# Will this change to a Trainium2 kernel pass its check?

The kernel runs 4 model parts in a row (moonenc, mixerb, ret350, qwenmoe) on the 8 cores of one Trainium2 chip. It is written with Tile and Bass and kept as a source tree under src/, which a build step joins into one file. The check builds it, runs it in the instruction-level simulator with the race detector on, and compares the outputs with a reference. The source before the change passes.

## The change

~~~diff
--- a/src/qwenmoe/attention.py
+++ b/src/qwenmoe/attention.py
@@ -1,44 +1,71 @@
 from src.common import vectors
 from src.common.base import ACT, ALU, AX, BF16, F32
 from src.qwenmoe.config import HEADS, TOKENS
-BLOCKS = ((0, 0), (1, 0), (1, 1))
-def scores(k, h):
-    nc, qT, kT = k.nc, k.buf("qw.qT"), k.buf("qw.kT")
-    rows = slice(64 * h, 64 * (h + 1))
-    ps = k.bank(3 + h, (128, 2, TOKENS), F32)
-    for j in range(2):
-        n, own = 128 * (j + 1), slice(128 * j, 128 * (j + 1))
+TURNS = ((0, 0), (1, 0), (1, 1))
+TILES = [(h, j) for h in range(HEADS) for j in range(2)]
+NAMES = ("scored", "topped", "lit", "scaled", "turned", "copied0", "copied1", "mixed", "out")
+class Attention:
+    def __init__(self, k):
+        self.k, self.nc = k, k.nc
+        self.qT, self.kT, self.v, self.top, self.sum, self.p, self.pT, self.mixT = (k.buf("qw." + n) for n in ("qT", "kT", "v", "max", "sum", "p", "pT", "mixT"))
+        self.ident, self.mask = k.buf("ident"), k.buf("qw.mask")
+        self.scores, self.flat, self.out = ([k.bank(b + h, s, d) for h in range(HEADS)] for b, s, d in ((3, (128, 2, TOKENS), F32), (5, (128, 3, 128), BF16), (0, (128, TOKENS), F32)))
+        self.sem = {n: k.signal("qwen_" + n) for n in NAMES}
+    def done(self):
+        lists = {
+            ("scored", 4): [self.qT, self.kT, self.mask],
+            ("topped", 4): self.scores,
+            ("lit", 4): [*self.scores, self.top],
+            ("scaled", 4): [self.p, self.sum],
+            ("turned", 2): [self.p, self.ident],
+            ("copied0", 1): [self.flat[0], self.pT],
+            ("copied1", 1): [self.flat[1], self.pT],
+            ("mixed", 2): [self.v, self.pT],
+            ("out", 2): [*self.out, self.mixT, self.k.buf("columns")],
+        }
+        return {(self.sem[n], count): [t[:] for t in tiles] for (n, count), tiles in lists.items()}
+    def score(self, i, h, j):
+        nc, ps, n, own = self.nc, self.scores[h], 128 * (j + 1), slice(128 * j, 128 * (j + 1))
+        rows = slice(64 * h, 64 * (h + 1))
         for s in range(2):
-            nc.tensor.matmul(ps[:, j, 0:n], lhsT=qT[rows, s, own], rhs=kT[rows, s, 0:n], start=s == 0, stop=False, skip_group_check=True)
-        nc.tensor.matmul(ps[:, j, own], lhsT=k.buf("ident")[:], rhs=k.buf("qw.mask")[:], start=False, stop=True, skip_group_check=True)
-        nc.vector.tensor_reduce(k.buf("qw.max")[:, h, j : j + 1], ps[:, j, 0:n], axis=AX.X, op=ALU.max, negate=True)
-    return ps
-def weights(k, h, ps):
-    nc, p, total = k.nc, k.buf("qw.p"), k.buf("qw.sum")
-    for j in range(2):
-        n = 128 * (j + 1)
-        nc.scalar.activation(p[:, h, j, 0:n], ps[:, j, 0:n], ACT.Exp, bias=k.buf("qw.max")[:, h, j : j + 1], accum_out=total[:, h, j : j + 1])
-    nc.vector.reciprocal(total[:, h, :], total[:, h, :])
-    for j in range(2):
-        n = 128 * (j + 1)
-        nc.vector.tensor_scalar(p[:, h, j, 0:n], p[:, h, j, 0:n], total[:, h, j : j + 1], None, op0=ALU.mult)
-def mixed(k, h):
-    nc, p, pT, v = k.nc, k.buf("qw.p"), k.buf("qw.pT"), k.buf("qw.v")
-    ps = k.bank(5 + h, (128, 3, 128), BF16)
-    for b, (j, i) in enumerate(BLOCKS):
-        nc.tensor.transpose(ps[:, b, :], p[:, h, j, 128 * i : 128 * (i + 1)], k.buf("ident")[:])
-    nc.vector.tensor_copy(pT[:, h], ps[:])
-    out = k.bank(h, (128, TOKENS), F32)
-    cols = slice(128 * h, 128 * (h + 1))
-    nc.tensor.matmul(out[:], lhsT=v[:, 0, cols], rhs=pT[:, h, 0:2].rearrange("p b t -> p (b t)"), start=True, stop=False, skip_group_check=True)
-    nc.tensor.matmul(out[:, 128:], lhsT=v[:, 1, cols], rhs=pT[:, h, 2], start=False, stop=True, skip_group_check=True)
-    nc.scalar.activation(k.buf("qw.mixT")[:, h], out[:], ACT.Identity, bias=vectors.columns(k, "qwenmoe_b_v")[:, h : h + 1])
+            nc.tensor.matmul(ps[:, j, 0:n], lhsT=self.qT[rows, s, own], rhs=self.kT[rows, s, 0:n], start=s == 0, stop=False, skip_group_check=True)
+        nc.tensor.matmul(ps[:, j, own], lhsT=self.ident[:], rhs=self.mask[:], start=False, stop=True, skip_group_check=True).then_inc(self.sem["scored"], 1)
+        nc.vector.wait_ge(self.sem["scored"], i + 1)
+        nc.vector.tensor_reduce(self.top[:, h, j : j + 1], ps[:, j, 0:n], axis=AX.X, op=ALU.max, negate=True).then_inc(self.sem["topped"], 1)
+        nc.scalar.wait_ge(self.sem["topped"], i + 1)
+        nc.scalar.activation(self.p[:, h, j, 0:n], ps[:, j, 0:n], ACT.Exp, bias=self.top[:, h, j : j + 1], accum_out=self.sum[:, h, j : j + 1]).then_inc(self.sem["lit"], 1)
+    def scale(self, h):
+        nc = self.nc
+        nc.vector.wait_ge(self.sem["lit"], 2 * (h + 1))
+        nc.vector.reciprocal(self.sum[:, h, :], self.sum[:, h, :])
+        for j in range(2):
+            p = self.p[:, h, j, 0 : 128 * (j + 1)]
+            nc.vector.tensor_scalar(p, p, self.sum[:, h, j : j + 1], None, op0=ALU.mult).then_inc(self.sem["scaled"], 1)
+    def turn(self, h):
+        nc = self.nc
+        nc.tensor.wait_ge(self.sem["scaled"], 2 * (h + 1))
+        for b, (j, i) in enumerate(TURNS):
+            last = nc.tensor.transpose(self.flat[h][:, b, :], self.p[:, h, j, 128 * i : 128 * (i + 1)], self.ident[:])
+        last.then_inc(self.sem["turned"], 1)
+        engine, copy = ((nc.scalar, nc.scalar.copy), (nc.vector, nc.vector.tensor_copy))[h]
+        engine.wait_ge(self.sem["turned"], h + 1)
+        copy(self.pT[:, h], self.flat[h][:]).then_inc(self.sem[f"copied{h}"], 1)
+    def mix(self, h):
+        nc, out, cols = self.nc, self.out[h], slice(128 * h, 128 * (h + 1))
+        nc.tensor.wait_ge(self.sem[f"copied{h}"], 1)
+        nc.tensor.matmul(out[:], lhsT=self.v[:, 0, cols], rhs=self.pT[:, h, 0:2].rearrange("p b t -> p (b t)"), start=True, stop=False, skip_group_check=True)
+        nc.tensor.matmul(out[:, 128:], lhsT=self.v[:, 1, cols], rhs=self.pT[:, h, 2], start=False, stop=True, skip_group_check=True).then_inc(self.sem["mixed"], 1)
+        nc.scalar.wait_ge(self.sem["mixed"], h + 1)
+        bias = vectors.columns(self.k, "qwenmoe_b_v")[:, h : h + 1]
+        nc.scalar.activation(self.mixT[:, h], out[:], ACT.Identity, bias=bias).then_inc(self.sem["out"], 1)
 def emit(k):
-    ps = [scores(k, h) for h in range(HEADS)]
-    for h in range(HEADS):
-        weights(k, h, ps[h])
-    for h in range(HEADS):
-        mixed(k, h)
+    a = Attention(k)
+    with k.tc.tile_critical(name="qwen_attention", done=a.done()):
+        for i, (h, j) in enumerate(TILES):
+            a.score(i, h, j)
+        for step in (a.scale, a.turn, a.mix):
+            for h in range(HEADS):
+                step(h)
     flat = lambda n: k.buf(n)[:].rearrange("p h t -> p (h t)")
     k.exchange.gather(k.buf("qw.mixall")[:].rearrange("p r h t -> p r (h t)"), flat("qw.mixT"), "R p f -> S p R f")
 
--- a/src/ret350/retention.py
+++ b/src/ret350/retention.py
@@ -1,28 +1,39 @@
 from src.common.base import ALU, F32
 from src.common.kernel import LOG_EXP
-from src.common.matmul import accumulate
 from src.ret350.config import BLOCKS, HALF, KSCALE, TOKENS
+ORDER = (2, 3, 0, 1)
+OUT = ((2, ORDER[:2]), (3, ORDER[:2]), (0, ORDER), (1, ORDER))
+NAMES = ("fed", "faded", "mixed", "measured", "copied")
+def halves(t):
+    return t.rearrange("p (m u h) -> p u m h", u=2, h=2)
 def emit(k):
     nc = k.nc
-    qT, kT, v, pT, mix, stats = (k.buf("rt." + n) for n in ("qT", "kT", "v", "pT", "mix", "stats"))
-    parts = lambda t: t.rearrange("p (m u h) -> p u m h", u=2, h=2)
-    for u in (2, 3, 0, 1):
-        ps, fade = k.bank(u, (128, TOKENS), F32), k.buf("rt.fade")[:, u % 2, :]
-        own = slice(u, None, BLOCKS)
-        if u >= 2:
-            accumulate(nc, ps[:], [(kT[:, s, own], qT[:, s, :]) for s in range(2)])
-            nc.vector.scalar_tensor_tensor(pT[:, u, :], ps[:], KSCALE, fade, op0=ALU.mult, op1=ALU.mult)
-        else:
-            half = ps[:, 0 : TOKENS // 2]
-            accumulate(nc, half, [(kT[:, s, own], parts(qT[:, s, :])[:, 0]) for s in range(2)])
-            nc.vector.scalar_tensor_tensor(parts(pT[:, u, :])[:, 0], half.rearrange("p (m h) -> p m h", h=2), KSCALE, parts(fade)[:, 1], op0=ALU.mult, op1=ALU.mult)
+    qT, kT, v, pT, mix, stats, fade = (k.buf("rt." + n) for n in ("qT", "kT", "v", "pT", "mix", "stats", "fade"))
+    scores = {u: k.bank(u, (128, TOKENS), F32) for u in ORDER}
+    out = [k.bank(4 + u, (128, HALF), F32) for u in range(BLOCKS)]
+    fed, faded, mixed, measured, copied = (k.signal("ret_" + n) for n in NAMES)
+    done = {(fed, BLOCKS): [qT, kT], (faded, BLOCKS): [fade, *scores.values()], (mixed, BLOCKS): [pT, v], (measured, BLOCKS): [stats, *out], (copied, BLOCKS): [mix, *out]}
+    with k.tc.tile_critical(name="retention", done={key: [t[:] for t in tiles] for key, tiles in done.items()}):
+        for i, u in enumerate(ORDER):
+            for s in range(2):
+                q = qT[:, s, :] if u >= 2 else halves(qT[:, s, :])[:, 0]
+                ps = scores[u][:] if u >= 2 else scores[u][:, 0 : TOKENS // 2]
+                last = nc.tensor.matmul(ps, lhsT=kT[:, s, u::BLOCKS], rhs=q, start=s == 0, stop=s == 1)
+            last.then_inc(fed, 1)
+            nc.vector.wait_ge(fed, i + 1)
+            table = fade[:, u % 2, :]
+            args = (pT[:, u, :], ps, table) if u >= 2 else (halves(pT[:, u, :])[:, 0], ps.rearrange("p (m h) -> p m h", h=2), halves(table)[:, 1])
+            nc.vector.scalar_tensor_tensor(args[0], args[1], KSCALE, args[2], op0=ALU.mult, op1=ALU.mult).then_inc(faded, 1)
+        for i, (block, seen) in enumerate(OUT):
+            nc.tensor.wait_ge(faded, len(seen))
+            for n, u in enumerate(seen):
+                last = nc.tensor.matmul(out[block][:], lhsT=pT[:, u, block::BLOCKS], rhs=v[:, u, :], start=n == 0, stop=n == len(seen) - 1)
+            last.then_inc(mixed, 1)
+            nc.vector.wait_ge(mixed, i + 1)
+            nc.vector.bn_stats(stats[:, block, :], out[block][:]).then_inc(measured, 1)
+            nc.scalar.wait_ge(measured, i + 1)
+            nc.scalar.copy(mix[:, block, :], out[block][:]).then_inc(copied, 1)
     k.table(LOG_EXP)
-    for b, seen in ((1, (2, 3)), (0, (2, 3, 0, 1))):
-        ps = k.bank(4 + b, (128, 2, HALF), F32)
-        for h in range(2):
-            accumulate(nc, ps[:, h, :], [(pT[:, u, 2 * b + h :: BLOCKS], v[:, u, :]) for u in seen])
-            nc.vector.bn_stats(stats[:, 2 * b + h, :], ps[:, h, :])
-        nc.scalar.copy(mix[:, 2 * b : 2 * b + 2, :], ps[:])
     k.exchange.scatter(k.buf("rt.statsall")[:], stats[:], "R (S a) u c -> S (u a) R c")
     k.exchange.scatter(k.buf("rt.mixall")[:], mix[:], "R (S a) u c -> S (u a) R c")
     k.warm(14, 3)
~~~

## Review

The diff moves both attention bodies into tile_critical blocks with semaphores from k.signal, tiles from k.buf and banks from k.bank. Where are bank, buf and signal defined, and which other places in src use tile_critical or signals?

~~~text
$ grep -rnE 'tile_critical|def (bank|buf|signal|table|columns)\b|\.signal\(|\.bank\(|alloc_semaphore' src
src/qwenmoe/start.py:6:        ps = k.bank(7, (128, 2, 128), BF16)
src/qwenmoe/attention.py:8:    ps = k.bank(3 + h, (128, 2, TOKENS), F32)
src/qwenmoe/attention.py:27:    ps = k.bank(5 + h, (128, 3, 128), BF16)
src/qwenmoe/attention.py:31:    out = k.bank(h, (128, TOKENS), F32)
src/qwenmoe/out_proj.py:9:        ps = k.bank(2 + u, (128, COLS), F32)
src/qwenmoe/qkv.py:9:        ps = k.bank(j, (128, 2, TOKENS), F32)
src/qwenmoe/qkv.py:22:    ps, cols = k.bank(2, (128, 2, COLS), F32), slice(2 * COLS, 3 * COLS)
src/mixerb/channel_mlp.py:10:    ps = k.bank(4, (128, CC, ROWS), F32)
src/mixerb/channel_norm.py:15:    px = k.bank(6, (128, CC, ROWS), F32)
src/mixerb/channel_norm.py:18:    ps = k.bank(7, (128, KC, ROWS), BF16)
src/mixerb/token_mix.py:11:    ps = k.bank(0, (128, TC, PER_CORE), F32)
src/mixerb/token_mix.py:22:        ps = k.bank(1 + g, (ROWS, 4, PER_CORE), F32)
src/ret350/start.py:6:        ps = k.bank(7 - i, (128, 4, 128), BF16)
src/ret350/mlp.py:17:    ps = k.bank(4, shape, F32)
src/ret350/gate.py:16:        ps = k.bank(4 + h, (128, 4, ROWS), F32)
src/ret350/out_proj.py:6:    ps = k.bank(0, (128, KC, ROWS), F32)
src/ret350/retention.py:10:        ps, fade = k.bank(u, (128, TOKENS), F32), k.buf("rt.fade")[:, u % 2, :]
src/ret350/retention.py:21:        ps = k.bank(4 + b, (128, 2, HALF), F32)
src/ret350/qkvg.py:9:        banks = [k.bank(2 * j + s, (128, TOKENS), F32) for s in range(2)]
src/ret350/qkvg.py:17:        ps = k.bank(4 + u, (128, 2 * HALF), F32)
src/common/arena.py:53:    def bank(self, first, shape, dtype):
src/common/stream.py:35:        self.ring = [tc.alloc_semaphore(f"stream{i}") for i in range(RING)]
src/common/stream.py:48:        with self.tc.tile_critical(name="load_" + names[0].replace(".", "_"), done={(sem, DMA_INC * len(todo)): [self.arena.get(n)[:] for n in names]}) as section:
src/common/mlp.py:19:    banks = [k.bank(BANKS[g], (128, part.stop - part.start, rows), F32) for g, part in enumerate(parts)]
src/common/mlp.py:20:    fed, summed, lit, over = (k.signal("mlp_" + n) for n in ("fed", "summed", "lit", "over"))
src/common/mlp.py:26:    with k.tc.tile_critical(name="mlp", done=done):
src/common/signals.py:6:            self.known[name] = self.tc.alloc_semaphore(name)
src/common/hand_over.py:4:    ps = k.bank(bank, (rows, chunks, 128), BF16)
src/common/vectors.py:27:    ps = k.bank(bank, (128, COUNT), BF16)
src/common/vectors.py:30:def columns(k, name):
src/common/norms.py:22:    ps = k.bank(bank, (128, n), F32)
src/common/kernel.py:11:    def buf(self, name):
src/common/kernel.py:13:    def bank(self, first, shape, dtype):
src/common/kernel.py:14:        return self.arena.bank(first, shape, dtype)
src/common/kernel.py:15:    def table(self, name):
src/common/kernel.py:18:        zeros, ps = self.buf("zeros"), self.bank(bank, (128, 512), F32)
src/moonenc/norm.py:9:    ps = k.bank(7, (KP, KC, ROWS), BF16)
src/moonenc/mlp.py:13:    y = k.bank(5, (ROWS, WIDTH), F32)
src/moonenc/attention.py:12:        self.sets = [k.bank(2 * i, (128, 2, 512), F32) for i in range(3)]
src/moonenc/attention.py:13:        self.flat, self.mix = k.bank(6, (128, 128), BF16), k.bank(7, (128, BLOCKS, VPAD), F32)
(46 lines in all)
~~~

Banks come from src/common/arena.py line 53, signals from src/common/signals.py line 6, and mlp, stream and likely moonenc attention use critical sections. How does arena.py place buffers and banks, and does a bank's tile fill whole PSUM banks?

~~~text
$ cat -n src/common/arena.py | sed -n '1,70p'
1	from dataclasses import dataclass
2	from src.common.base import PSUM, nbytes
3	SBUF_BYTES = 205 * 1024
4	BANK_BYTES = 2048
5	BANKS = 8
6	ALIGN = 64
7	@dataclass(frozen=True)
8	class Buf:
9	    name: str
10	    shape: tuple
11	    dtype: object
12	    first: str
13	    last: str
14	    @property
15	    def size(self):
16	        n = nbytes(self.dtype)
17	        for d in self.shape[1:]:
18	            n *= d
19	        return -(-n // ALIGN) * ALIGN
20	def solve(bufs, stages):
21	    at = {s: i for i, s in enumerate(stages)}
22	    placed, offsets = [], {}
23	    for b in sorted(bufs, key=lambda b: (-b.size, at[b.first])):
24	        assert b.name not in offsets and at[b.first] <= at[b.last], b
25	        taken = sorted((o, o + p.size) for o, p in placed if at[p.first] <= at[b.last] and at[b.first] <= at[p.last])
26	        offset = 0
27	        for low, high in taken:
28	            if offset + b.size <= low:
29	                break
30	            offset = max(offset, high)
31	        placed.append((offset, b))
32	        offsets[b.name] = offset
33	    return offsets, max(o + p.size for o, p in placed)
34	class Arena:
35	    def __init__(self, tc, stack, bufs, stages):
36	        self.bufs = {b.name: b for b in bufs}
37	        self.stages = stages
38	        self.offsets, self.used = solve(bufs, stages)
39	        assert self.used <= SBUF_BYTES, f"the plan needs {self.used} of {SBUF_BYTES} bytes"
40	        self.sbuf = stack.enter_context(tc.tile_pool(name="arena", bufs=1))
41	        self.psum = stack.enter_context(tc.tile_pool(name="banks", bufs=1, space=PSUM))
42	        self.stage = stages[0]
43	        self.live, self.count = {}, 0
44	    def enter(self, stage):
45	        self.stage = stage
46	    def get(self, name):
47	        b, at = self.bufs[name], self.stages.index
48	        assert at(b.first) <= at(self.stage) <= at(b.last), f"{name} used in {self.stage}, planned {b.first}..{b.last}"
49	        if name not in self.live:
50	            tag = name.replace(".", "_")
51	            self.live[name] = self.sbuf.tile(list(b.shape), b.dtype, name=tag, tag=tag, offset=self.offsets[name])
52	        return self.live[name]
53	    def bank(self, first, shape, dtype):
54	        self.count += 1
55	        tag = f"bank{first}_{self.count}"
56	        return self.psum.tile(list(shape), dtype, name=tag, tag=tag, offset=first * BANK_BYTES)
~~~

The first result put signal caching at src/common/signals.py line 6 and table at src/common/kernel.py line 15. How do signals work?

~~~text
$ grep -rnE '.*' src/common/signals.py
1:class Signals:
2:    def __init__(self, tc):
3:        self.tc, self.known = tc, {}
4:    def __call__(self, name):
5:        if name not in self.known:
6:            self.known[name] = self.tc.alloc_semaphore(name)
7:        return self.known[name]
~~~

The lines show that arena.bank allocates at bank number times 2048 and that signals are cached by name, so a stage run twice would get the same semaphores. Does schedule.py, or another place in src, run these stages once, and where do the rt. and qw. buffers live?

~~~text
$ grep -rnE 'qw\.(qT|kT|v|max|sum|p|pT|mixT|mask|mixall)"|rt\.(qT|kT|v|pT|mix|stats|fade)"|"ident"|"columns"|^(HEADS|TOKENS|BLOCKS|HALF|KSCALE).*|Stage\(|attention\.emit|retention|qwenmoe import' src
src/qwenmoe/config.py:1:TOKENS, ROWS, BLOCKS = 256, 32, 2
src/qwenmoe/config.py:3:HEADS, HEAD = 2, 128
src/qwenmoe/start.py:10:                nc.tensor.transpose(ps[rows, c, :], k.buf("qw.tables")[:, i, c, :], k.buf("ident")[:])
src/qwenmoe/start.py:14:    out = k.buf("qw.mask")
src/qwenmoe/plan.py:17:        Buf("qw.mask", (128, 128), BF16, "rt.mlp", "qw.attn"),
src/qwenmoe/plan.py:26:        Buf("qw.qT", (128, 2, TOKENS), BF16, "qw.qkv", "qw.attn"),
src/qwenmoe/plan.py:27:        Buf("qw.kT", (128, 2, TOKENS), BF16, "qw.qkv", "qw.attn"),
src/qwenmoe/plan.py:28:        Buf("qw.v", (128, 2, COLS), BF16, "qw.qkv", "qw.attn"),
src/qwenmoe/plan.py:29:        Buf("qw.max", (128, HEADS, 2), F32, "qw.attn", "qw.attn"),
src/qwenmoe/plan.py:30:        Buf("qw.sum", (128, HEADS, 2), F32, "qw.attn", "qw.attn"),
src/qwenmoe/plan.py:31:        Buf("qw.p", (128, HEADS, 2, TOKENS), BF16, "qw.attn", "qw.attn"),
src/qwenmoe/plan.py:32:        Buf("qw.pT", (128, HEADS, 3, 128), BF16, "qw.attn", "qw.attn"),
src/qwenmoe/plan.py:33:        Buf("qw.mixT", (128, HEADS, TOKENS), BF16, "qw.attn", "qw.out"),
src/qwenmoe/plan.py:34:        Buf("qw.mixall", (128, CORES, HEADS, TOKENS), BF16, "rt.core", "qw.out"),
src/qwenmoe/attention.py:4:BLOCKS = ((0, 0), (1, 0), (1, 1))
src/qwenmoe/attention.py:6:    nc, qT, kT = k.nc, k.buf("qw.qT"), k.buf("qw.kT")
src/qwenmoe/attention.py:13:        nc.tensor.matmul(ps[:, j, own], lhsT=k.buf("ident")[:], rhs=k.buf("qw.mask")[:], start=False, stop=True, skip_group_check=True)
src/qwenmoe/attention.py:14:        nc.vector.tensor_reduce(k.buf("qw.max")[:, h, j : j + 1], ps[:, j, 0:n], axis=AX.X, op=ALU.max, negate=True)
src/qwenmoe/attention.py:17:    nc, p, total = k.nc, k.buf("qw.p"), k.buf("qw.sum")
src/qwenmoe/attention.py:20:        nc.scalar.activation(p[:, h, j, 0:n], ps[:, j, 0:n], ACT.Exp, bias=k.buf("qw.max")[:, h, j : j + 1], accum_out=total[:, h, j : j + 1])
src/qwenmoe/attention.py:26:    nc, p, pT, v = k.nc, k.buf("qw.p"), k.buf("qw.pT"), k.buf("qw.v")
src/qwenmoe/attention.py:29:        nc.tensor.transpose(ps[:, b, :], p[:, h, j, 128 * i : 128 * (i + 1)], k.buf("ident")[:])
src/qwenmoe/attention.py:35:    nc.scalar.activation(k.buf("qw.mixT")[:, h], out[:], ACT.Identity, bias=vectors.columns(k, "qwenmoe_b_v")[:, h : h + 1])
src/qwenmoe/attention.py:43:    k.exchange.gather(k.buf("qw.mixall")[:].rearrange("p r h t -> p r (h t)"), flat("qw.mixT"), "R p f -> S p R f")
src/qwenmoe/out_proj.py:7:    nc, mix, y, every = k.nc, k.buf("qw.mixall"), k.buf("qw.y"), k.buf("qw.yall")
src/qwenmoe/qkv.py:25:    nc.scalar.copy(k.buf("qw.v")[:], ps[:])
src/mixerb/config.py:1:TOKENS, WIDTH, Y = 640, 768, 416
src/mixerb/channel_norm.py:19:    strided(nc, ps, hn, k.buf("ident"), KC)
src/schedule.py:9:from src.qwenmoe import attention as qwen_attention, norm as qwen_norm, out_proj as qwen_out, plan as qwen_plan, qkv as qwen_qkv, start as qwen_start
src/schedule.py:10:from src.ret350 import gate, mlp as ret_mlp, norm as ret_norm, out_proj as ret_out, plan as ret_plan, qkvg, retention, start as ret_start
src/schedule.py:56:        for s, f in (("qkv", qkv.emit), ("attn", attention.emit), ("out", out_proj.emit), ("mlp", mlp.emit)):
src/schedule.py:68:    out["rt.core"] = [lambda: retention.emit(k), lambda: send(1), lambda: meet("qw.hT", "qw.xcols", "qw.mixall", "qw.yall", also=[every[2]], more=1)]
src/schedule.py:73:    out["qw.attn"] = [lambda: store(0, 0, 5), lambda: store(1, 0, 5), lambda: store(2, 128, 4), lambda: qwen_attention.emit(k)]
src/ret350/config.py:1:TOKENS, FIRST, ROWS, BLOCKS = 512, 128, 64, 4
src/ret350/config.py:4:HEADS, DK, DV, HALF = 4, 256, 512, 256
src/ret350/config.py:10:KSCALE = 0.0625
src/ret350/start.py:8:            nc.tensor.transpose(ps[:, c, :], k.buf("rt.tables")[:, i, c, :], k.buf("ident")[:])
src/ret350/start.py:17:    nc, gap, out = k.nc, k.buf("rt.gap"), k.buf("rt.fade")
src/ret350/gate.py:15:        nc.vector.tensor_scalar(diag[:, h, :], k.buf("ident")[0:ROWS, 0:ROWS], r[:, h : h + 1], 0.5, op0=ALU.mult, op1=ALU.mult)
src/ret350/plan.py:25:        Buf("rt.fade", (128, 2, TOKENS), F32, "m1.attn", "rt.core"),
(63 lines in all)
~~~

The list shows rt.core and qw.attn emitted at src/schedule.py lines 68 and 73, with store and send calls near them; qw.p and qw.pT live in qw.attn alone. What runs before and after both stages, and can anything else raise these counts?

~~~text
$ cat -n src/schedule.py | sed -n '26,98p'
26	    every = [nc.dram_tensor(f"y{i}all", [CORES, rows, n], BF16)[:, :, :] for i, (rows, n) in enumerate(((80, 416), (80, 768), (64, 1024)))]
27	    meet = lambda *names, also=(), more=0: k.exchange.meet([*(k.buf(n)[:] for n in names), *also], len(names) + len(also) + more)
28	    send = lambda i: rank0.send(k, every[i], k.buf(f"y{i}")[:], every[i])
29	    store = lambda i, first, blocks: rank0.store_rows(k, outs[i], every[i], k.buf(f"y{i}")[:], first, blocks)
30	    def setup():
31	        k.table(LOG_EXP)
32	        moon_start.load_rows(k)
33	        consts.make(k)
34	        meet("m0.all", "m0.mix")
35	        moon_start.pads(k)
36	    def late_setup():
37	        mixer_start.load_rows(k)
38	        vectors.make(k, 5)
39	        ret_start.tables(k)
40	        mixer_start.reorder(k)
41	    def ret_fold():
42	        for _ in fold(k, k.buf("rt.w"), k.buf("rt.raw"), vectors.columns(k, "ret350_g_a"), 6, 2, [k.buf("rt.fold")[:]]):
43	            pass
44	    def qwen_fold():
45	        work = [k.buf("qw.fold")[:, i] for i in range(2)]
46	        for _ in fold(k, k.buf("qw.w"), k.buf("qw.raw"), vectors.columns(k, "qwenmoe_g_a"), 8, 8, work):
47	            pass
48	    def ret_mlp_and_fold():
49	        ps = ret_mlp.emit(k)
50	        qwen_start.mask(k)
51	        qwen_fold()
52	        ret_mlp.finish(k, ps)
53	        qwen_start.tables(k)
54	    out = {"setup": [setup]}
55	    for i in range(2):
56	        for s, f in (("qkv", qkv.emit), ("attn", attention.emit), ("out", out_proj.emit), ("mlp", mlp.emit)):
57	            out[f"m{i}.{s}"] = [lambda f=f, i=i: f(k, i)]
58	    out["m0.qkv"] += [lambda: moon_start.tables(k), lambda: ret_start.gaps(k), lambda: consts.make_late(k)]
59	    out["m0.attn"] += [lambda: meet("m1.all", "m1.mix")]
60	    out["m1.qkv"] += [late_setup]
61	    out["m1.attn"] += [lambda: ret_start.fade(k), lambda: meet("mx.hch", "mx.tmall", also=[every[0]])]
62	    out["mx.norm"] = [lambda: norm.emit(k)]
63	    out["mx.tok"] = [lambda: token_mix.emit(k), lambda: send(0), lambda: meet("rt.hT", "rt.sgall", "rt.statsall", "rt.mixall", also=[every[1]])]
64	    out["mx.cnorm"] = [lambda: channel_norm.emit(k)]
65	    out["mx.chan"] = [lambda: channel_mlp.emit(k)]
66	    out["rt.norm"] = [lambda: ret_norm.emit(k), ret_fold]
67	    out["rt.qkvg"] = [lambda: qkvg.emit(k), lambda: hand_over.tokens_first(k, k.buf("y1")[:], k.buf("y1T")[:], 6, nc.scalar.copy)]
68	    out["rt.core"] = [lambda: retention.emit(k), lambda: send(1), lambda: meet("qw.hT", "qw.xcols", "qw.mixall", "qw.yall", also=[every[2]], more=1)]
69	    out["rt.out"] = [lambda: gate.emit(k), lambda: ret_out.emit(k)]
70	    out["rt.mlp"] = [ret_mlp_and_fold]
71	    out["qw.norm"] = [lambda: qwen_norm.emit(k)]
72	    out["qw.qkv"] = [lambda: hand_over.tokens_first(k, k.buf("y2")[:], k.buf("y2T")[:], 3, nc.scalar.copy), lambda: qwen_qkv.emit(k), lambda: qwen_norm.residual(k), lambda: send(2)]
73	    out["qw.attn"] = [lambda: store(0, 0, 5), lambda: store(1, 0, 5), lambda: store(2, 128, 4), lambda: qwen_attention.emit(k)]
74	    out["qw.out"] = [lambda: qwen_out.emit(k), lambda: qwen_out.store(k)]
75	    return out
76	def run(tc, stack, ins, outs):
77	    arena = Arena(tc, stack, all_bufs(), STAGES)
78	    groups = moon_plan.groups(ins) + [Group("m0.attn", vectors.loads(ins))] + mixer_plan.groups(ins) + ret_plan.groups(ins, qwen_plan.groups(ins))
79	    k = Kernel(tc, ins, outs, arena, Stream(tc, arena, groups))
80	    todo = steps(k, ins, outs)
81	    stack.enter_context(tc.manual_schedule(engines=ORDERED))
82	    for stage in STAGES:
83	        arena.enter(stage)
84	        with tc.nc.named_scope(stage):
85	            for step in todo.get(stage, ()):
86	                step()
87	            k.stream.pump(stage)
88	    k.exchange.leave()
~~~

Lines 63 to 82 show both stages listed once, under manual_schedule with engines ORDERED, and meet and store calls around them. What do the docs say of tile_critical and of order inside one engine?

~~~text
$ grep -rnE 'tile_critical|same[- ]engine|class .*Critical|read.after.write|pipelin.*(hazard|order|drain)|in-order|back-to-back' docs
(library or docs, not printed)
~~~

The Tile page, 02-tile.md line 118, says that Tile adds no waits between the instructions of a section's body, even inside one engine, and 02-vector-engine.md lines 313 to 355 concern consecutive VectorE instructions. Is the reciprocal of qw.sum, read next as a per-partition scalar by tensor_scalar in scale, safe with no semaphore?

~~~text
$ cat -n docs/trainium-docs/engines/02-vector-engine.md | sed -n '309,368p'
(library or docs, not printed)
~~~

Line 325 of 02-vector-engine.md reports, for trn2 with relaxed ordering (the default there) and two VectorE operations in a row that have no semaphore between them, stale reads of a [P,1] tensor_reduce statistic that the second takes as its per-partition scalar; scale in the diff has no wait after its reciprocal. Does the race detector in lib/concourse order or report two accesses from one engine?

~~~text
$ grep -rnE 'same[-_ ]engine|program order|in.order.*engine|engine.*in.order|race.detector|same_engine' lib/concourse
(library or docs, not printed)
~~~

Those lines name the detector but do not show its rule for one engine. The class form in the diff matches src/moonenc/attention.py. Which waits do the existing passing sections put between two dependent VectorE operations?

~~~text
$ grep -rnE 'wait_ge|then_inc|reciprocal|tile_critical|drain|nc\.vector|self\.sem|done' src/moonenc/attention.py
14:        self.sem = {n: k.signal("attn_" + n) for n in NAMES}
15:    def done(self):
17:        out = {(self.sem[n], BLOCKS): [t[:] for t in tiles] for n, tiles in lists.items()}
18:        return out | {(self.sem["mixed"], 1): [self.pT[:], self.v[:], self.mix[:]]}
21:            engine.wait_ge(self.sem[name], count)
30:        last.then_inc(self.sem["scored"], 1)
31:        self.wait(nc.vector, "scored", j + 1)
32:        nc.vector.tensor_reduce(self.qk[:, j, 0, HEAD:VPAD], s[:, :, 0:HALF], axis=AX.XY, op=ALU.max, negate=True).then_inc(self.sem["topped"], 1)
37:        heads.twice(nc, self.flat[:], self.qk[:, j, 0, :], self.ident).then_inc(self.sem["turned"], 1)
38:        self.wait(nc.vector, "turned", j + 1)
39:        nc.vector.tensor_copy(self.qmT[:, self.own(j)], self.flat[:]).then_inc(self.sem["copied"], 1)
50:        last.then_inc(self.sem["fed"], 1)
53:        nc.scalar.activation(self.pT[:, j, 384:TOKENS], ps[:, 1, 0:256], ACT.Exp, scale=SCALE).then_inc(self.sem["lit"], 1)
59:            last.then_inc(self.sem["mixed"], 1)
69:    with k.tc.tile_critical(name="attention", done=a.done()):
73:    nc.vector.reciprocal(r[:], a.mix[:, :, HEAD])
74:    nc.vector.tensor_tensor(mine[:], a.mix[:, :, 0:HEAD], r[:].unsqueeze(2).to_broadcast([128, BLOCKS, HEAD]), op=ALU.mult)
~~~

The moonenc lines show waits between engines, and its reciprocal at line 73 stands after the section opened at line 69, where Tile can add waits. What does the Tile page, 02-tile.md line 118 onward, promise inside the body?

~~~text
$ cat -n docs/trainium-docs/programming-models/02-tile.md | sed -n '116,172p'
(library or docs, not printed)
~~~

The Tile page puts order inside the body on the kernel even on one engine. Hence sum's reciprocal stays unguarded; does a documentation line say whether the detector reports it, or strict ordering excuses it?

~~~text
$ grep -rnE '([Rr]ace detector|detect_race|CoreSim|[Ss]imulator).{0,260}(one engine|same engine|same-engine|program order|own engine|[Ss]trict|relaxed|DVE|Vector|stale)' docs
(library or docs, not printed)
~~~

Those lines do not show whether the detector reports such a pair; 02-psum.md line 189 is among them, on colliding accesses of two engines to one PSUM bank. The stub race_detector.pyi remains. Which pairs on one engine or in one PSUM bank does it order or report?

~~~text
$ grep -rnE 'engine|PSUM|psum|bank|order|held|pipeline' lib/concourse/race_detector.pyi
(library or docs, not printed)
~~~

The stub, lines 45 to 48, describes PsumBankConflict; one of its two cases is unordered accesses by two engines to the same PSUM bank inside one quadrant of 32 partitions, where a read counts too and the bytes need not overlap. Both j halves of one head share a bank in score, so that likely fires as well; a rule for a dependent pair on VectorE was not shown. Does the check confirm a data race?

## Verdict

1. The change puts both attention cores into tile_critical sections with done. Order within the body, even on one engine, is left to the kernel.
2. PSUM placement: arena.py line 56 puts a bank at its number times 2048. A qwen score tile is 2 x 256 x 4 = 2048 bytes, so j=0 and j=1 of one head share bank 3 + h.
3. After scored reaches 1, VectorE reduces j=0 while TensorE goes on to j=1 in that bank with no wait; ScalarE's Exp of j=0 is likewise unordered with TensorE's j=1 and with the VectorE reduction of j=1. The detector stub, lines 45 to 48, describes that collision. That collision likely fires.
4. In scale, reciprocal writes qw.sum and tensor_scalar reads it as a scalar on VectorE with no semaphore. Tile likely added that wait before; now nothing does. Whether the detector reports such a pair stayed open.
5. Retention gives each score and output block its own bank, and measured orders VectorE before ScalarE, so no such collision opens there.
6. Counts: each semaphore is raised by one engine, stages are listed once in schedule.py, and waits follow earlier increments, so no deadlock shows. The done entries name the last users. The semaphore limit stayed unread.
7. Steps 3 and 4 weigh most: unordered accesses, a data race.

Forecast: data race.

## The check

~~~text
tile_stack_moonenc_mixerb_ret350_qwenmoe.py: 51 modules, 1414 lines
E   concourse.bass_interp.WorkerRaceCondition: Worker process crashed during simulation: 1 (exit code 1), 2 (exit code 1), 3 (exit code 1), 4 (exit code 1), 5 (exit code 1), 6 (exit code 1), 7 (exit code 1), 8 (exit code 1)
E   Worker 1 raised bass_rust.PsumBankConflict: PSUM bank conflict (core 0): DVE READ(bank3_99_3573) and the earlier PE WRITE(bank3_99_3573) both use PSUM bank 3, partitions 0-31, and nothing orders them: the earlier instruction is PE instruction #2210 and engine DVE is only synchronized with PE instructions through #2207. Two engines may not access one 2048-byte PSUM bank within the same 32-partition quadrant at the same time, reads included and whether or not their bytes overlap (here partitions 0-127 on PE and 0-127 on DVE): the bank is one single-ported RAM per partition and the hardware does not arbitrate. On trn2 the NEFF runs to completion and NRT reports TRAINIUM_NC_ERROR_TYPE_PSUM_COLLISION (NRT_EXEC_COMPLETED_WITH_ERR, code 1004), a colliding read can return corrupted data and a colliding Activation or DVE write is mostly dropped; measured for every pairing of a PE write, an Activation read or write and a DVE read or write in one block, clean across quadrants and across banks. Order the two with a semaphore wait, or put them on different banks. (neuron-cc's scheduler fences
E   Prior Instruction I-3590 :  PE Matmult out=[dt.float32@bank3_99_3573_set+384:[[512, 128], [1, 128]]] in=[dt.bfloat16@qw_mask_2790_set:[[128, 128], [1, 128]], dt.bfloat16@ident_119_set:[[128, 128], [1, 128]]] start_tensor_calc=False stop_tensor_calc=True tile_size=(128, 128) tile_position=(0, 0)  update:S[qwen_scored]++1 layer=timed_kernel/qw.attn
E   Current Instruction I-3585 : DVE TensorReduce wait:S[PE_88]>=688 out=[dt.float32@qw_max_3568_set:[[4, 128], [1, 1]]] in=[dt.float32@bank3_99_3573_set:[[512, 128], [1, 128]]] op=AluOpType.max axis=AxisListType.X negate=True  update:S[qwen_topped]++1 layer=timed_kernel/qw.attn
E   Prior WRITE AP: PhysicalAccessPattern(ap=[[512, 128], [1, 128]], offset=384, dtype=dt.float32, dynamic_ap_info=None, memref='bank3_99_3573', memsetref='bank3_99_3573_set', shape_register=None, bass_ap=None)
E   Current READ AP: PhysicalAccessPattern(ap=[[512, 128], [1, 128]], offset=0, dtype=dt.float32, dynamic_ap_info=None, memref='bank3_99_3573', memsetref='bank3_99_3573_set', shape_register=None, bass_ap=None)
E   Prior Instruction Traceback:
E     File "test_sim_stack_moonenc_mixerb_ret350_qwenmoe.py", line 1161, in test_tile_stack_moonenc_mixerb_ret350_qwenmoe
E       _rtest()
E     File "test_sim_stack_moonenc_mixerb_ret350_qwenmoe.py", line 867, in test_tile_stack_moonenc_mixerb_ret350_qwenmoe
E       _ret = tile_stack_moonenc_mixerb_ret350_qwenmoe_kernel(tc, ins, outs)
E     File "src/main.py:8, in tile_stack_moonenc_mixerb_ret350_qwenmoe_kernel
E       schedule__run(tc, stack, {name: whole(t) for name, t in ins.items()}, [whole(t) for t in outs])
E     File "src/schedule.py:86, in schedule__run
E       step()
E     File "src/schedule.py:73, in <lambda>
E       out["qw.attn"] = [lambda: store(0, 0, 5), lambda: store(1, 0, 5), lambda: store(2, 128, 4), lambda: qwenmoe_attention__emit(k)]
E     File "src/qwenmoe/attention.py:65, in qwenmoe_attention__emit
E       a.score(i, h, j)
E     File "src/qwenmoe/attention.py:32, in score
E       nc.tensor.matmul(ps[:, j, own], lhsT=self.ident[:], rhs=self.mask[:], start=False, stop=True, skip_group_check=True).then_inc(self.sem["scored"], 1)
E   Current Instruction Traceback:
E     File "test_sim_stack_moonenc_mixerb_ret350_qwenmoe.py", line 1161, in test_tile_stack_moonenc_mixerb_ret350_qwenmoe
E       _rtest()
E     File "test_sim_stack_moonenc_mixerb_ret350_qwenmoe.py", line 867, in test_tile_stack_moonenc_mixerb_ret350_qwenmoe
E       _ret = tile_stack_moonenc_mixerb_ret350_qwenmoe_kernel(tc, ins, outs)
E     File "src/main.py:8, in tile_stack_moonenc_mixerb_ret350_qwenmoe_kernel
E       schedule__run(tc, stack, {name: whole(t) for name, t in ins.items()}, [whole(t) for t in outs])
E     File "src/schedule.py:86, in schedule__run
E       step()
E     File "src/schedule.py:73, in <lambda>
E       out["qw.attn"] = [lambda: store(0, 0, 5), lambda: store(1, 0, 5), lambda: store(2, 128, 4), lambda: qwenmoe_attention__emit(k)]
E     File "src/qwenmoe/attention.py:65, in qwenmoe_attention__emit
E       a.score(i, h, j)
E     File "src/qwenmoe/attention.py:34, in score
E       nc.vector.tensor_reduce(self.top[:, h, j : j + 1], ps[:, j, 0:n], axis=common_base__AX.X, op=common_base__ALU.max, negate=True).then_inc(self.sem["topped"], 1)
E   (The other workers' errors are in this exception's `raised`, and on stderr.)
1 failed
~~~

## Finding the cause

The check confirmed the data race: a PSUM bank conflict in bank 3 between the VectorE reduction of j=0 and the TensorE mask matmul of j=1. The bank list named src/common/mlp.py as another critical section. How does it place banks, and does it guard dependent operations on one engine?

~~~text
$ cat -n src/common/mlp.py | sed -n '1,60p'
1	from dataclasses import dataclass
2	from src.common.base import ACT, ALU, F32
3	BANKS = (0, 1, 2, 3)
4	@dataclass
5	class Mlp:
6	    hT: object
7	    up: object
8	    pairs: object
9	    hidT: object
10	    down: object
11	    out: object
12	    groups: list
13	    bias: object = None
14	    wide: object = None
15	def emit(k, m):
16	    nc, (_, chunks, rows) = k.nc, m.hidT.shape
17	    per_bank = 512 // rows
18	    parts = [slice(a, min(a + per_bank, chunks)) for a in range(0, chunks, per_bank)]
19	    banks = [k.bank(BANKS[g], (128, part.stop - part.start, rows), F32) for g, part in enumerate(parts)]
20	    fed, summed, lit, over = (k.signal("mlp_" + n) for n in ("fed", "summed", "lit", "over"))
21	    n = len(parts)
22	    done = {(fed, n): [m.hT[:], m.up[:]], (lit, n): [b[:] for b in banks], (over, 1): [m.hidT[:], m.down[:], m.out[:]]}
23	    if m.bias is not None:
24	        done[(summed, n)] = [k.buf("columns")[:]]
25	        done[(lit, n)].append(m.wide[:])
26	    with k.tc.tile_critical(name="mlp", done=done):
27	        for g, (part, ps) in enumerate(zip(parts, banks)):
28	            for c in range(part.start, part.stop):
29	                last = _group(nc, ps[:, c - part.start, :], m.pairs(c))
30	            last.then_inc(fed, 1)
31	            _light(nc, m, g, part, ps, fed, summed, lit)
32	        ready = 0
33	        for out, operands in m.groups:
34	            for c in range(chunks):
35	                if c // per_bank >= ready:
36	                    ready += 1
37	                    nc.tensor.wait_ge(lit, ready)
38	                lhsT, rhs = operands(c)
39	                last = nc.tensor.matmul(out, lhsT=lhsT, rhs=rhs, start=c == 0, stop=c == chunks - 1, skip_group_check=True)
40	        last.then_inc(over, 1)
41	def _group(nc, out, pairs):
42	    for i, (lhsT, rhs) in enumerate(pairs):
43	        last = nc.tensor.matmul(out, lhsT=lhsT, rhs=rhs, start=i == 0, stop=i == len(pairs) - 1)
44	    return last
45	def _light(nc, m, g, part, ps, fed, summed, lit):
46	    src = ps[:]
47	    if m.bias is None:
48	        nc.scalar.wait_ge(fed, g + 1)
49	    else:
50	        src = m.wide[:, g % 2, 0 : part.stop - part.start, :]
51	        nc.vector.wait_ge(fed, g + 1)
52	        if g >= 2:
53	            nc.vector.wait_ge(lit, g - 1)
54	        nc.vector.tensor_tensor(src, ps[:], m.bias[:, part].unsqueeze(2).to_broadcast(list(ps.shape)), op=ALU.add).then_inc(summed, 1)
55	        nc.scalar.wait_ge(summed, g + 1)
56	    nc.scalar.activation(m.hidT[:, part, :], src, ACT.Gelu_apprx_tanh).then_inc(lit, 1)
57	def transposed(w, hidT, out):
58	    def group(c):
59	        cols = slice(128 * c, 128 * (c + 1))
60	        return out[:, c, :], lambda m: (w[:, m, cols], hidT[:, m, :])
~~~

The mlp section gives each part its own bank, and its waits are all between engines, so the lines do not settle order on one engine. Where else does src take banks 2 and 7 around qw.attn, and what do warm and hand_over pass as bank?

~~~text
$ grep -rnE '\.warm\(|def warm|def tokens_first|hand_over\.[a-z_]+\(|bank\(2|bank\(7|bank\(bank|self\.bank\(|vectors\.make' src
src/qwenmoe/norm.py:14:    k.warm(12, 7)
src/qwenmoe/start.py:6:        ps = k.bank(7, (128, 2, 128), BF16)
src/qwenmoe/out_proj.py:9:        ps = k.bank(2 + u, (128, COLS), F32)
src/qwenmoe/qkv.py:22:    ps, cols = k.bank(2, (128, 2, COLS), F32), slice(2 * COLS, 3 * COLS)
src/mixerb/norm.py:17:    k.warm(18, 3)
src/mixerb/channel_norm.py:18:    ps = k.bank(7, (128, KC, ROWS), BF16)
src/mixerb/token_mix.py:27:    k.warm(28, 3)
src/schedule.py:38:        vectors.make(k, 5)
src/schedule.py:67:    out["rt.qkvg"] = [lambda: qkvg.emit(k), lambda: hand_over.tokens_first(k, k.buf("y1")[:], k.buf("y1T")[:], 6, nc.scalar.copy)]
src/schedule.py:72:    out["qw.qkv"] = [lambda: hand_over.tokens_first(k, k.buf("y2")[:], k.buf("y2T")[:], 3, nc.scalar.copy), lambda: qwen_qkv.emit(k), lambda: qwen_norm.residual(k), lambda: send(2)]
src/ret350/norm.py:16:    k.warm(16, 7)
src/ret350/start.py:6:        ps = k.bank(7 - i, (128, 4, 128), BF16)
src/ret350/mlp.py:12:    k.warm(4, 7)
src/ret350/mlp.py:15:    k.warm(4, 7)
src/ret350/retention.py:39:    k.warm(14, 3)
src/ret350/qkvg.py:9:        banks = [k.bank(2 * j + s, (128, TOKENS), F32) for s in range(2)]
src/common/hand_over.py:2:def tokens_first(k, out, yT, bank, copy):
src/common/hand_over.py:4:    ps = k.bank(bank, (rows, chunks, 128), BF16)
src/common/vectors.py:27:    ps = k.bank(bank, (128, COUNT), BF16)
src/common/norms.py:22:    ps = k.bank(bank, (128, n), F32)
src/common/kernel.py:17:    def warm(self, n, bank):
src/common/kernel.py:18:        zeros, ps = self.buf("zeros"), self.bank(bank, (128, 512), F32)
src/moonenc/norm.py:8:    k.warm(warm, 3)
src/moonenc/norm.py:9:    ps = k.bank(7, (KP, KC, ROWS), BF16)
src/moonenc/attention.py:12:        self.sets = [k.bank(2 * i, (128, 2, 512), F32) for i in range(3)]
src/moonenc/attention.py:13:        self.flat, self.mix = k.bank(6, (128, 128), BF16), k.bank(7, (128, BLOCKS, VPAD), F32)
src/moonenc/attention.py:76:    k.warm(14, 5)
src/moonenc/out_proj.py:8:    ps = k.bank(7, (KP, KC, ROWS), BF16)
src/moonenc/qkv.py:17:    k.warm(18, 5)
~~~

The second hazard is the reciprocal of qw.sum read next by tensor_scalar in scale, still undecided for the simulator. What do the library's lines on RaceCondition or engine completion say of a dependent pair on one engine?

~~~text
$ grep -rnE 'RaceCondition|own engine|one engine|same engine|earlier instruction|back.to.back' lib/concourse/race_detector.pyi
(library or docs, not printed)
~~~

Banks 2 and 7 appear in qw.norm's warm, qwenmoe start, qkv and out_proj, and not beside the section's tiles; the stub's lines on RaceCondition state no rule for a dependent pair on VectorE. Do the documentation lines on semaphores or reads after writes say that the simulator reports such a pair?

~~~text
$ grep -rnE '(RAW|read-after-write|RaceCondition|accum_out|stale).{0,200}(semaphore|race|detector|simulator)' docs
(library or docs, not printed)
~~~

Those lines do not say whether the simulator reports the pair. The lit increment hangs on an activation with accum_out. Does bass.py return the instruction that writes accum_out, so that lit also covers sum?

~~~text
$ grep -rnE 'accum_out|ReadAccumulator|read_accum|ActivationReadAcc' lib/concourse/bass.py
(library or docs, not printed)
~~~

The lines in bass.py up to 1226 cover custom operations and do not show the activation. Where does the activation call stand in lib/concourse?

~~~text
$ grep -rnE 'def activation\(|def reciprocal\(|acc_flags|accumulator_read|read_accumulator|AccumRead|ACTIVATION_READ' lib/concourse
(library or docs, not printed)
~~~

The activation stub stands in bass_core_rust.pyi at line 489. What does its text say of accum_out and of the instruction that is returned, which decides whether lit shows that sum is written?

~~~text
$ cat -n lib/concourse/bass_core_rust.pyi | sed -n '485,535p'
(library or docs, not printed)
~~~

The activation stub shows a single returned instruction with accum_out as an operand, which does not contradict lit covering sum. The named fault is the shared bank; the reciprocal still has no wait before tensor_scalar. Does a bank per (h, j), with a wait behind each reciprocal, clear the check?

PsumBankConflict in qw.attn names a VectorE TensorReduce reading bank3_99 at offset 0 and the TensorE mask matmul at offset 384 in the same bank. In Attention.__init__ of src/qwenmoe/attention.py one score tile per head holds both j halves in one 2048-byte bank. In score, TensorE raises scored for j=0 and runs on into j=1 without waiting, while VectorE, released by scored, reduces j=0; only instructions through #2207 are ordered, and the mask matmul is #2210. The move into tile_critical set it off, since Tile adds no waits between the body's instructions. The same loss left scale's reciprocal of qw.sum unguarded before tensor_scalar reads it on VectorE; whether the detector reports that pair was not seen.

~~~diff
--- a/src/qwenmoe/attention.py
+++ b/src/qwenmoe/attention.py
@@ -3,19 +3,21 @@
 from src.qwenmoe.config import HEADS, TOKENS
 TURNS = ((0, 0), (1, 0), (1, 1))
 TILES = [(h, j) for h in range(HEADS) for j in range(2)]
-NAMES = ("scored", "topped", "lit", "scaled", "turned", "copied0", "copied1", "mixed", "out")
+NAMES = ("scored", "topped", "lit", "inverted", "scaled", "turned", "copied0", "copied1", "mixed", "out")
 class Attention:
     def __init__(self, k):
         self.k, self.nc = k, k.nc
         self.qT, self.kT, self.v, self.top, self.sum, self.p, self.pT, self.mixT = (k.buf("qw." + n) for n in ("qT", "kT", "v", "max", "sum", "p", "pT", "mixT"))
         self.ident, self.mask = k.buf("ident"), k.buf("qw.mask")
-        self.scores, self.flat, self.out = ([k.bank(b + h, s, d) for h in range(HEADS)] for b, s, d in ((3, (128, 2, TOKENS), F32), (5, (128, 3, 128), BF16), (0, (128, TOKENS), F32)))
+        self.scores = [k.bank(b, (128, 2, TOKENS), F32) for b in (3, 4, 7, 2)]
+        self.flat, self.out = ([k.bank(b + h, s, d) for h in range(HEADS)] for b, s, d in ((5, (128, 3, 128), BF16), (0, (128, TOKENS), F32)))
         self.sem = {n: k.signal("qwen_" + n) for n in NAMES}
     def done(self):
         lists = {
             ("scored", 4): [self.qT, self.kT, self.mask],
             ("topped", 4): self.scores,
             ("lit", 4): [*self.scores, self.top],
+            ("inverted", 2): [self.sum],
             ("scaled", 4): [self.p, self.sum],
             ("turned", 2): [self.p, self.ident],
             ("copied0", 1): [self.flat[0], self.pT],
@@ -25,7 +27,7 @@
         }
         return {(self.sem[n], count): [t[:] for t in tiles] for (n, count), tiles in lists.items()}
     def score(self, i, h, j):
-        nc, ps, n, own = self.nc, self.scores[h], 128 * (j + 1), slice(128 * j, 128 * (j + 1))
+        nc, ps, n, own = self.nc, self.scores[i], 128 * (j + 1), slice(128 * j, 128 * (j + 1))
         rows = slice(64 * h, 64 * (h + 1))
         for s in range(2):
             nc.tensor.matmul(ps[:, j, 0:n], lhsT=self.qT[rows, s, own], rhs=self.kT[rows, s, 0:n], start=s == 0, stop=False, skip_group_check=True)
@@ -37,7 +39,8 @@
     def scale(self, h):
         nc = self.nc
         nc.vector.wait_ge(self.sem["lit"], 2 * (h + 1))
-        nc.vector.reciprocal(self.sum[:, h, :], self.sum[:, h, :])
+        nc.vector.reciprocal(self.sum[:, h, :], self.sum[:, h, :]).then_inc(self.sem["inverted"], 1)
+        nc.vector.wait_ge(self.sem["inverted"], h + 1)
         for j in range(2):
             p = self.p[:, h, j, 0 : 128 * (j + 1)]
             nc.vector.tensor_scalar(p, p, self.sum[:, h, j : j + 1], None, op0=ALU.mult).then_inc(self.sem["scaled"], 1)
~~~

The check likely passes: each of the four score tiles has its own bank, so TensorE, VectorE and ScalarE meet in a bank only in the order of scored and topped, and each reciprocal is complete before its tensor_scalar reads. A remaining risk is a bank tile still held by an earlier stage.

~~~text
tile_stack_moonenc_mixerb_ret350_qwenmoe.py: 51 modules, 1417 lines
Relative error of output 0 in the simulator: 4.237e-03
Relative error of output 1 in the simulator: 5.106e-03
Relative error of output 2 in the simulator: 7.607e-03
Relative error of output 3 in the simulator: 8.337e-03
1 passed
~~~

The fix was run again with one part left out at a time (lines of the changed kernel):
- src/qwenmoe/attention.py:6: needed; without it: E   KeyError: 'inverted'
- src/qwenmoe/attention.py:12: needed; without it: E   IndexError: list index out of range
- src/qwenmoe/attention.py:19: not needed, the check passes without it.
- src/qwenmoe/attention.py:28: needed; without it: E   concourse._compat.FailWithoutRetryException: tile_critical(done=...) section critical_3581_qwen_attention (traced at src/qwenmoe/attention.py:65): no instruction of the body reads or writes bank7_
- src/qwenmoe/attention.py:40: needed; without it: E   concourse.bass_interp.WorkerRaceCondition: Worker process crashed during simulation: 1 (exit code 1), 2 (exit code 1), 3 (exit code 1), 4 (exit code 1), 5 (exit code 1), 6 (exit code 1), 7 (exit c

What is left of the fix, which passes:

~~~diff
--- a/src/qwenmoe/attention.py
+++ b/src/qwenmoe/attention.py
@@ -3,13 +3,14 @@
 from src.qwenmoe.config import HEADS, TOKENS
 TURNS = ((0, 0), (1, 0), (1, 1))
 TILES = [(h, j) for h in range(HEADS) for j in range(2)]
-NAMES = ("scored", "topped", "lit", "scaled", "turned", "copied0", "copied1", "mixed", "out")
+NAMES = ("scored", "topped", "lit", "inverted", "scaled", "turned", "copied0", "copied1", "mixed", "out")
 class Attention:
     def __init__(self, k):
         self.k, self.nc = k, k.nc
         self.qT, self.kT, self.v, self.top, self.sum, self.p, self.pT, self.mixT = (k.buf("qw." + n) for n in ("qT", "kT", "v", "max", "sum", "p", "pT", "mixT"))
         self.ident, self.mask = k.buf("ident"), k.buf("qw.mask")
-        self.scores, self.flat, self.out = ([k.bank(b + h, s, d) for h in range(HEADS)] for b, s, d in ((3, (128, 2, TOKENS), F32), (5, (128, 3, 128), BF16), (0, (128, TOKENS), F32)))
+        self.scores = [k.bank(b, (128, 2, TOKENS), F32) for b in (3, 4, 7, 2)]
+        self.flat, self.out = ([k.bank(b + h, s, d) for h in range(HEADS)] for b, s, d in ((5, (128, 3, 128), BF16), (0, (128, TOKENS), F32)))
         self.sem = {n: k.signal("qwen_" + n) for n in NAMES}
     def done(self):
         lists = {
@@ -25,7 +26,7 @@
         }
         return {(self.sem[n], count): [t[:] for t in tiles] for (n, count), tiles in lists.items()}
     def score(self, i, h, j):
-        nc, ps, n, own = self.nc, self.scores[h], 128 * (j + 1), slice(128 * j, 128 * (j + 1))
+        nc, ps, n, own = self.nc, self.scores[i], 128 * (j + 1), slice(128 * j, 128 * (j + 1))
         rows = slice(64 * h, 64 * (h + 1))
         for s in range(2):
             nc.tensor.matmul(ps[:, j, 0:n], lhsT=self.qT[rows, s, own], rhs=self.kT[rows, s, 0:n], start=s == 0, stop=False, skip_group_check=True)
@@ -37,7 +38,8 @@
     def scale(self, h):
         nc = self.nc
         nc.vector.wait_ge(self.sem["lit"], 2 * (h + 1))
-        nc.vector.reciprocal(self.sum[:, h, :], self.sum[:, h, :])
+        nc.vector.reciprocal(self.sum[:, h, :], self.sum[:, h, :]).then_inc(self.sem["inverted"], 1)
+        nc.vector.wait_ge(self.sem["inverted"], h + 1)
         for j in range(2):
             p = self.p[:, h, j, 0 : 128 * (j + 1)]
             nc.vector.tensor_scalar(p, p, self.sum[:, h, j : j + 1], None, op0=ALU.mult).then_inc(self.sem["scaled"], 1)
~~~

## Why

In src/qwenmoe/attention.py, the changed score kept both j halves of a head in one PSUM bank. The scored semaphore released VectorE's reduction of j=0, but nothing ordered that read with TensorE's j=1 mask matmul; by 02-tile.md, Tile adds no waits between the instructions of a tile_critical body. The first run raised PsumBankConflict for that pair in bank 3. In scale, tensor_scalar followed qw.sum's reciprocal without a wait. Leaving out the line-40 edit gave WorkerRaceCondition, though the cut text names no pair. Leaving out the scores[i] edit stopped at an unused bank7 tile and leaving out line 12's at an IndexError, so no run isolates the bank separation. To carry away: halves sharing a bank passed as ordinary code and failed inside this tile_critical section, where a bank per half with a wait behind each reciprocal passed.

Read before the verdict: src/common/arena.py:1-70, src/schedule.py:26-98, docs/trainium-docs/engines/02-vector-engine.md:309-368, docs/trainium-docs/programming-models/02-tile.md:116-172.
